# Will this change to a Trainium2 kernel pass its check?

The kernel runs 3 model parts in a row (aimv2, helium, llama1b) on the 8 cores of one Trainium2 chip. It is written with Tile and Bass and kept as a source tree under src/, which a build step joins into one file. The check builds it, runs it in the instruction-level simulator with the race detector on, and compares the outputs with a reference. The source before the change passes.

## The change

~~~diff
--- a/src/aimv2/loads.py
+++ b/src/aimv2/loads.py
@@ -18,15 +18,18 @@
 def load_own(k, p):
     own = k.ins["aimv2_x"][:, ds(k.pid * P, P)].rearrange("(t p) c -> p t c", p=P)
     k.nc.gpsimd.dma_start(p.xs[:], own)
-def load_rest(k, p):
+def load_up(k, p):
     ins = k.ins
-    down = ins["aimv2_w_down"]
-    k.stream.load("load_mlp", [
+    k.stream.load("load_up", [
         (p.wo, p.wo[:], ins["aimv2_w_o"][:, :].rearrange("(k p) c -> p k c", p=P)),
         (p.wg, p.wg[:], ins["aimv2_w_gate"][:, :].rearrange("(k p) c -> p k c", p=P)),
         (p.wu, p.wu[:], ins["aimv2_w_up"][:, :].rearrange("(k p) c -> p k c", p=P)),
+        *gains.loads(k, k.gains.second, gains.SECOND),
+    ])
+def load_down(k, p, after):
+    down = k.ins["aimv2_w_down"]
+    k.stream.load("load_down", [
         (p.wd, p.wd[:, 0:2, :], down[0 : 2 * P, :].rearrange("(k p) c -> p k c", p=P)),
         (p.wd, p.wd[0:96, 2, :], down[2 * P :, :]),
-        *gains.loads(k, k.gains.second, gains.SECOND),
-    ])
+    ], after=after)
 
--- a/src/aimv2/mlp_down.py
+++ b/src/aimv2/mlp_down.py
@@ -5,7 +5,7 @@
 def run(k, p, t):
     nc = k.nc
     k.pe.wait(p.at["turned", t])
-    for g, (lane, copy) in enumerate(((k.act, nc.scalar.copy), (k.dve, nc.vector.tensor_copy))):
+    for g, (lane, copy) in enumerate(((k.dve, nc.vector.tensor_copy), (k.act, nc.scalar.copy))):
         bank = k.bank[AIMV2.down[t][g]]
         k.take(k.pe, AIMV2.down[t][g])
         for i in range(4):
--- a/src/aimv2/project.py
+++ b/src/aimv2/project.py
@@ -10,11 +10,10 @@
     n = k.pe.add(nc.tensor.matmul(out, p.xs[:, t, :], k.consts.ident[:], start=False, stop=True))
     k.pe.over(p.wo, p.mixR[t], p.xs)
     k.dve.wait(n)
-    n = k.dve.add(nc.vector.tensor_copy(p.x1s[t][:], out))
+    k.dve.add(nc.vector.tensor_copy(p.x1s[t][:], out))
     k.dve.over(p.x1s[t])
-    k.act.wait(n)
-    k.give(k.act.add(nc.scalar.copy(p.x1f[t][:], out)), number)
-    k.act.over(bank, p.x1f[t])
+    k.give(k.dve.add(nc.vector.tensor_copy(p.x1f[t][:], out)), number)
+    k.dve.over(bank, p.x1f[t])
 def send(k, p, t):
     k.exchange.gather(p.x1R[t][:], p.x1s[t][:], "R p c -> S p R c")
 
--- a/src/common/lanes.py
+++ b/src/common/lanes.py
@@ -5,6 +5,12 @@
     lane: "Lane"
     section: int
     n: int
+def flat(marks):
+    for m in marks:
+        if isinstance(m, tuple):
+            yield from flat(m)
+        elif m is not None:
+            yield m
 class Lane:
     def __init__(self, tc, engine, name):
         self.engine, self.sem = engine, tc.alloc_semaphore(name)
@@ -16,9 +22,12 @@
         self.n += 1
         return Mark(self, self.section, self.n)
     def wait(self, *marks):
-        for m in marks:
-            if m is not None and m.section == self.section:
-                self.engine.wait_ge(m.lane.sem, m.n)
+        last = {}
+        for m in flat(marks):
+            if m.section == self.section and m.n > last.get(m.lane.sem.num, m).n - 1:
+                last[m.lane.sem.num] = m
+        for m in last.values():
+            self.engine.wait_ge(m.lane.sem, m.n)
     def over(self, *tensors):
         self.done.setdefault((self.sem, self.n), []).extend(t[:] for t in tensors)
 class Lanes:
--- a/src/helium/loads.py
+++ b/src/helium/loads.py
@@ -1,15 +1,20 @@
 from src.common.stream import pieces
 from src.common.types import P
 from src.helium.config import HEADS
-def load_front(k, b, half, after):
-    ins, loads = k.ins, []
+def rows(k, b, half, names):
     w, first = ((b.wqkv, 0), (b.wtwin, 1024))[half]
-    for c, n, name in ((0, HEADS * P, "helium_w_q"), (HEADS * P, P, "helium_w_k"), (HEADS * P + P, P, "helium_w_v")):
-        src = ins[name][first : first + 1024, :].rearrange("(k p) c -> p k c", p=P)
-        loads.append((w, w[:, :, c : c + n], src))
-    if half:
-        for raw, name in ((b.cosn, "helium_cos"), (b.sinn, "helium_sin")):
-            loads.append((raw, raw[:], ins[name][:, :].rearrange("(t p) c -> p t c", p=P)))
+    loads = []
+    for c, n, name in ((0, HEADS * P, "q"), (HEADS * P, P, "k"), (HEADS * P + P, P, "v")):
+        if name in names:
+            src = k.ins[f"helium_w_{name}"][first : first + 1024, :].rearrange("(k p) c -> p k c", p=P)
+            loads.append((w, w[:, :, c : c + n], src))
+    return loads
+def load_queries(k, b):
+    k.stream.load("load_queries", rows(k, b, 0, "q"))
+def load_front(k, b, after):
+    loads = rows(k, b, 0, "kv") + rows(k, b, 1, "qkv")
+    for raw, name in ((b.cosn, "helium_cos"), (b.sinn, "helium_sin")):
+        loads.append((raw, raw[:], k.ins[name][:, :].rearrange("(t p) c -> p t c", p=P)))
     k.stream.load("load_helium", loads, after=after)
 def load_back(k, b, after):
     src = k.ins["helium_w_o"][:, :].rearrange("(k p) c -> p k c", p=P)
--- a/src/llama1b/loads.py
+++ b/src/llama1b/loads.py
@@ -1,10 +1,11 @@
 from src.common.stream import pieces
 from src.common.types import P
 from src.llama1b.config import FIRST, HEAD, HEADS, KT, SEQS
-def load_cache(k, c, which, after):
+def load_cache(k, c, which, halves, after):
     tensor, name = {"k": (c.kc, "llama1b_k_past"), "v": (c.vc, "llama1b_v_past")}[which]
     src = k.ins[name][:, 0, :, :].rearrange("b (p t) e -> p b t e", p=P)
-    k.stream.load("load_cache", pieces(tensor, tensor[:], src, 8), after=after)
+    both = pieces(tensor, tensor[:], src, SEQS // 2)
+    k.stream.load("load_cache", [both[i] for i in halves], after=after)
 def load_front(k, c, after):
     ins, loads = k.ins, []
     for first, n, name in ((0, HEADS * HEAD, "q"), (HEADS * HEAD, HEAD, "k"), ((HEADS + 1) * HEAD, HEAD, "v")):
--- a/src/schedule.py
+++ b/src/schedule.py
@@ -45,7 +45,7 @@
     return [
         (a_loads.load_entry, a),
         (consts.first,), CUT,
-        (a_loads.load_index,), (a_loads.load_rest, a), (h_loads.load_front, b, 0, []),
+        (a_loads.load_index,), (a_loads.load_up, a), (h_loads.load_queries, b),
         (warm, 7, 4), (turn, a, 0), (copy, a, 0, dve), (squares, a, 0), (warm, 7, 3), CUT,
         (gains.turn, 7, 1), CUT,
         (turn, a, 1), (copy, a, 1, dve), (squares, a, 1), (turn, a, 2), (copy, a, 2, dve), (squares, a, 2),
@@ -73,12 +73,12 @@
         (project, a, 1), (send_x1, a, 1), gain(dve, a.wg, range(3)), (mix, a, 0), (send_mix, a, 0),
         (project, a, 2), (send_x1, a, 2), gain(dve, a.wg, range(3, 8)), gain(act, a.wu, range(2)),
         (project, a, 3), (send_x1, a, 3), gain(dve, a.wu, range(4, 8)), gain(act, a.wu, range(2, 4)), (warm, 4, 4),
-        (sq, a, 1, dve), (h_loads.load_front, b, 1, [a.sq[1]]), (h_loads.load_back, b, [a.sq[1]]),
+        (sq, a, 1, dve), (a_loads.load_down, a, [a.x1R[1]]), (h_loads.load_front, b, [a.x1R[1]]),
         (up, a, 1, 0), (sums, a, 1), (roots, a, 1), (up, a, 1, 1), (activate, a, 1), (project, a, 0), (send_x1, a, 0),
-        (sq, a, 2, dve), (up, a, 2, 0), (sums, a, 2), (roots, a, 2), (turn, a, 1), (warm, 2, 1), (down, a, 1), (send_down, a, 1),
+        (sq, a, 2, dve), (up, a, 2, 0), (turn, a, 1), (sums, a, 2), (roots, a, 2), (down, a, 1), (send_down, a, 1),
         (up, a, 2, 1), (activate, a, 2), (sq, a, 3, act), add_up(0, 1),
-        (up, a, 3, 0), (sums, a, 3), (roots, a, 3), (turn, a, 2), (down, a, 2), (send_down, a, 2),
-        (a_fold.run, a, 1), (a_fold.send, a, 1), add_up(2, 3, 4, 5, 6, 7),
+        (up, a, 3, 0), (sums, a, 3), (roots, a, 3), (turn, a, 2),
+        (a_fold.run, a, 1), (a_fold.send, a, 1), (down, a, 2), (send_down, a, 2), add_up(2, 3, 4, 5, 6, 7),
         (up, a, 3, 1), (sq, a, 0, act), (h_weights.angles, b), (activate, a, 3),
         (up, a, 0, 0), (sums, a, 0), (roots, a, 0), (up, a, 0, 1),
     ]
@@ -93,17 +93,18 @@
     def mix(t):
         return [(h_att.mix, b, t, 0), (h_att.mix, b, t, 1), (h_att.send, b, t)]
     return [
-        *front(0)[:1], (l_loads.load_cache, c, "k", [b.sq[0]]), (l_loads.load_front, c, [b.sq[0]]), *front(0)[1:],
+        *front(0)[:1], (h_loads.load_back, b, [a.zR[0]]), (l_loads.load_front, c, [a.zR[0]]),
+        (l_loads.load_cache, c, "k", [0], [a.zR[0]]), *front(0)[1:],
         (fold, a, 2), (send_z, a, 2), (a_up.activate, a, 0), *rotate(0), (turn, a, 3), (warm, 2, 1),
         (scores, b, 0, 0), (scores, b, 0, 1), (warm, 2, 2), (weights, b, 0, 0), (warm, 2, 1), (weights, b, 0, 1), (turn, a, 0),
         (warm, 2, 2), *mix(0),
-        (down, a, 3), (send_down, a, 3), *front(1), (warm, 2, 10),
-        (h_project.run, b, 0), (l_enter.pick, b, c), (l_enter.send, c),
-        (fold, a, 3), (send_z, a, 3), *rotate(1), keys[0], (scores, b, 1, 0), (scores, b, 1, 1), keys[1],
+        (down, a, 3), (send_down, a, 3), *front(1), *keys[:2], (warm, 2, 4),
+        (h_project.run, b, 0), (l_loads.load_cache, c, "k", [1], [b.mixR[0]]), (l_enter.pick, b, c), (l_enter.send, c),
+        (fold, a, 3), (send_z, a, 3), *rotate(1), keys[2], (scores, b, 1, 0), (scores, b, 1, 1), keys[3],
         (a_fold.rows, a, 1), (a_fold.rows, a, 2), (warm, 2, 2),
-        (l_enter.gain, c), (l_loads.load_cache, c, "v", [c.xg]), (l_loads.load_back, c, [c.xg]),
+        (l_enter.gain, c), (l_loads.load_cache, c, "v", [0, 1], [c.xR]), (l_loads.load_back, c, [c.xR]),
         (l_qkv.products, c, 0), (l_enter.sums, c), (l_enter.roots, c), (weights, b, 1, 0), (weights, b, 1, 1),
-        (l_qkv.products, c, 1), (l_qkv.tables, c), (l_qkv.rotate, c), *mix(1), *keys[2:], (a_fold.rows, a, 3),
+        (l_qkv.products, c, 1), (l_qkv.tables, c), (l_qkv.rotate, c), *mix(1), (a_fold.rows, a, 3),
         (l_scores.spread, c), *front(2)[:4], (l_scores.scores, c), (outputs.send_first, a, b), (outputs.store_first, a, b),
         *front(2)[4:], (l_scores.weights, c), (down, a, 0), (send_down, a, 0),
         (h_norm.tables, b, 2), (h_qkv.swap, b, 2), (h_qkv.values, b, 2), (l_mix.turn, c),
~~~

## Review

The diff regroups loads and moves them in the list, swaps the lanes of mlp_down, drops a wait in project and rewrites Lane.wait. Where are stream.load, take and give defined?

~~~text
$ grep -rnE 'def (load|take|give|wait|over|add|gather|pieces|put|section|cut|run_all)\b|stream\.load|class ' src
src/aimv2/plan.py:57:class Plan(Places):
src/aimv2/loads.py:13:    k.stream.load("load_gains", first, queue="scalar")
src/aimv2/loads.py:14:    k.stream.load("load_entry", rows + projections)
src/aimv2/loads.py:24:    k.stream.load("load_mlp", [
src/common/arena.py:28:class Arena:
src/common/gains.py:5:class Gains:
src/common/core.py:5:class Core(Lanes):
src/common/core.py:15:    def take(self, lane, *names):
src/common/core.py:24:    def give(self, mark, *names):
src/common/stream.py:3:class Stream:
src/common/stream.py:9:    def load(self, name, loads, queue="sync", after=()):
src/common/stream.py:25:def pieces(tensor, dst, src, step):
src/common/lanes.py:4:class Mark:
src/common/lanes.py:8:class Lane:
src/common/lanes.py:14:    def add(self, inst):
src/common/lanes.py:18:    def wait(self, *marks):
src/common/lanes.py:22:    def over(self, *tensors):
src/common/lanes.py:24:class Lanes:
src/common/lanes.py:35:    def section(self, name):
src/common/consts.py:21:class Consts:
src/common/places.py:3:class Places:
src/common/exchange.py:7:class Exchange:
src/common/exchange.py:21:    def gather(self, received, sent, pattern):
src/build.py:43:class Module:
src/build.py:112:            self.edit(n.lineno, line.index(n.name.encode(), line.index(b"class " if isinstance(n, ast.ClassDef) else b"def ", n.col_offset) + 4), n.name, self.prefix + n.name)
src/build.py:158:def load(name):
src/llama1b/plan.py:45:class Plan(Places):
src/llama1b/loads.py:7:    k.stream.load("load_cache", pieces(tensor, tensor[:], src, 8), after=after)
src/llama1b/loads.py:16:    k.stream.load("load_llama1b", loads, after=after)
src/llama1b/loads.py:19:    k.stream.load("load_llama1b_o", pieces(c.wo, c.wo[:], src, 8), after=after)
src/helium/plan.py:36:class Plan(Places):
src/helium/loads.py:13:    k.stream.load("load_helium", loads, after=after)
src/helium/loads.py:16:    k.stream.load("load_helium_o", pieces(b.wo, b.wo[:], src, 8), after=after)
~~~

The grep named the shared machinery: src/common/stream.py, core.py, lanes.py, exchange.py, places.py and arena.py. What is the text of src/common/lanes.py?

~~~text
$ grep -rnE '^' src/common/lanes.py
1:from contextlib import contextmanager
2:from dataclasses import dataclass
3:@dataclass(frozen=True)
4:class Mark:
5:    lane: "Lane"
6:    section: int
7:    n: int
8:class Lane:
9:    def __init__(self, tc, engine, name):
10:        self.engine, self.sem = engine, tc.alloc_semaphore(name)
11:        self.n, self.section, self.done = 0, 0, None
12:    def begin(self, section, done):
13:        self.n, self.section, self.done = 0, section, done
14:    def add(self, inst):
15:        inst.then_inc(self.sem, 1)
16:        self.n += 1
17:        return Mark(self, self.section, self.n)
18:    def wait(self, *marks):
19:        for m in marks:
20:            if m is not None and m.section == self.section:
21:                self.engine.wait_ge(m.lane.sem, m.n)
22:    def over(self, *tensors):
23:        self.done.setdefault((self.sem, self.n), []).extend(t[:] for t in tensors)
24:class Lanes:
25:    def __init__(self, tc):
26:        nc = tc.nc
27:        self.tc, self.sections = tc, 0
28:        self.touched = {}
29:        self.pe = Lane(tc, nc.tensor, "pe")
30:        self.act = Lane(tc, nc.scalar, "act")
31:        self.dve = Lane(tc, nc.vector, "dve")
32:        self.pool = Lane(tc, nc.gpsimd, "pool")
33:        self.all = (self.pe, self.act, self.dve, self.pool)
34:    @contextmanager
35:    def section(self, name):
36:        self.sections += 1
37:        self.touched.clear()
38:        done = {}
39:        for lane in self.all:
40:            lane.begin(self.sections, done)
(45 lines in all)
~~~

The grep placed Stream.load at line 9 of src/common/stream.py and showed no body. How does load use after, and on which queue?

~~~text
$ cat -n src/common/stream.py | sed -n '1,40p'
1	RING = 12
2	WINDOW = 3
3	class Stream:
4	    def __init__(self, tc):
5	        self.tc, self.nc = tc, tc.nc
6	        self.ring = [tc.alloc_semaphore(f"load{i}") for i in range(RING)]
7	        self.total = [0] * RING
8	        self.next = 0
9	    def load(self, name, loads, queue="sync", after=()):
10	        done, count, engine, window = {}, {}, getattr(self.nc, queue), WINDOW if after else 0
11	        with self.tc.tile_critical(name=name, done=done):
12	            if after:
13	                engine.keepalive_nop([engine.lower_ap(t[:]) for t in after])
14	                done[self.ring[self.next % RING], 16] = [t[:] for t in after]
15	            listed = {(self.next + j) % RING for j in range(len(loads))}
16	            for tensor, dst, src in loads:
17	                i, behind = self.next % RING, (self.next - window) % RING
18	                if window:
19	                    engine.wait_ge(self.ring[behind], count.get(behind, 0 if behind in listed else self.total[behind]))
20	                self.next += 1
21	                count[i] = count.get(i, 0) + 16
22	                self.total[i] += 16
23	                engine.dma_start(dst, src).then_inc(self.ring[i], 16)
24	                done.setdefault((self.ring[i], count[i]), []).append(tensor[:])
25	def pieces(tensor, dst, src, step):
26	    n = dst.shape[1]
27	    return [(tensor, dst[:, i : min(i + step, n)], src[:, i : min(i + step, n)]) for i in range(0, n, step)]
~~~

With after given, Stream.load waits on ring[behind] for self.total when behind is outside the listed loads; after also sets a done entry of 16. Where does tile_critical stand in lib/concourse?

~~~text
$ grep -rnE 'def tile_critical|critical.*(sem|done|clear)|(sem|done).*critical|keepalive_nop' lib/concourse
(library or docs, not printed)
~~~

The grep placed tile_critical at line 849 of lib/concourse/tile_rust.pyi and a note on waiting for it at line 673. What does the description say on done and on clearing of its semaphores?

~~~text
$ cat -n lib/concourse/tile_rust.pyi | sed -n '845,924p'
(library or docs, not printed)
~~~

The stub gave only the signature of tile_critical and did not show how done or clearing works; that stays open. Where do the loads stand in the lists of src/schedule.py?

~~~text
$ cat -n src/schedule.py | sed -n '36,115p'
36	        c = l_plan.Plan(k.arena, b.work_end, b.receive_end)
37	        k.gains = gains.Gains(k.arena, k.consts.end, arena.CONSTS_END)
38	        with exchange.opened(tc, a.received + b.received + c.received, 32) as k.exchange, tc.manual_schedule():
39	            play(k, "enter", enter(k, a, b, c))
40	            play(k, "aimv2", aimv2(k, a, b, c))
41	            play(k, "helium", helium(k, a, b, c))
42	def enter(k, a, b, c):
43	    dve = k.dve
44	    turn, copy, squares = a_norm.turn, a_norm.copy, a_norm.squares
45	    return [
46	        (a_loads.load_entry, a),
47	        (consts.first,), CUT,
48	        (a_loads.load_index,), (a_loads.load_rest, a), (h_loads.load_front, b, 0, []),
49	        (warm, 7, 4), (turn, a, 0), (copy, a, 0, dve), (squares, a, 0), (warm, 7, 3), CUT,
50	        (gains.turn, 7, 1), CUT,
51	        (turn, a, 1), (copy, a, 1, dve), (squares, a, 1), (turn, a, 2), (copy, a, 2, dve), (squares, a, 2),
52	        (turn, a, 3), (copy, a, 3, dve), (squares, a, 3), (warm, 7, 1), (a_norm.roots, a),
53	        (a_loads.load_own, a),
54	        (consts.rest,), CUT,
55	    ]
56	def aimv2(k, a, b, c):
57	    act, dve = k.act, k.dve
58	    scores, exponents, weights, copy, mix, send_mix = a_att.scores, a_att.exponents, a_att.weights, a_att.copy, a_att.mix, a_att.send
59	    project, send_x1 = a_project.run, a_project.send
60	    gain = lambda lane, w, tiles: (a_up.gains, a, lane, w, tiles)
61	    add_up = lambda *tiles: (h_weights.add_up, b, tiles)
62	    sq, up, sums, roots = a_up.squares, a_up.products, a_up.sums, a_up.roots
63	    activate, turn, down, send_down = a_up.activate, a_up.turn, a_down.run, a_down.send
64	    queries, keys, values = a_qkv.copy_queries, a_qkv.copy_keys, a_qkv.copy_values
65	    return [
66	        (a_qkv.gains, a, dve, range(8)), (a_norm.diagonals, a), (a_qkv.products, a),
67	        (queries, a, 1, 1), (keys, a), (queries, a, 2, 2), (values, a),
68	        (scores, a, 1), (scores, a, 2), (scores, a, 3), (exponents, a, 1), (queries, a, 0, 1), (scores, a, 0), (exponents, a, 2),
69	        (warm, 4, 2), (weights, a, 1), (exponents, a, 3), (warm, 5, 2), (copy, a, 1, dve), (mix, a, 1), (send_mix, a, 1),
70	        (weights, a, 2), (warm, 6, 1), (copy, a, 2, act), (exponents, a, 0), (mix, a, 2), (send_mix, a, 2),
71	        (weights, a, 3), (warm, 5, 2), (copy, a, 3, dve), (mix, a, 3), (send_mix, a, 3),
72	        (gains.turn, 4, 2), (weights, a, 0), (warm, 6, 1), (copy, a, 0, act), (warm, 4, 5),
73	        (project, a, 1), (send_x1, a, 1), gain(dve, a.wg, range(3)), (mix, a, 0), (send_mix, a, 0),
74	        (project, a, 2), (send_x1, a, 2), gain(dve, a.wg, range(3, 8)), gain(act, a.wu, range(2)),
75	        (project, a, 3), (send_x1, a, 3), gain(dve, a.wu, range(4, 8)), gain(act, a.wu, range(2, 4)), (warm, 4, 4),
76	        (sq, a, 1, dve), (h_loads.load_front, b, 1, [a.sq[1]]), (h_loads.load_back, b, [a.sq[1]]),
77	        (up, a, 1, 0), (sums, a, 1), (roots, a, 1), (up, a, 1, 1), (activate, a, 1), (project, a, 0), (send_x1, a, 0),
78	        (sq, a, 2, dve), (up, a, 2, 0), (sums, a, 2), (roots, a, 2), (turn, a, 1), (warm, 2, 1), (down, a, 1), (send_down, a, 1),
79	        (up, a, 2, 1), (activate, a, 2), (sq, a, 3, act), add_up(0, 1),
80	        (up, a, 3, 0), (sums, a, 3), (roots, a, 3), (turn, a, 2), (down, a, 2), (send_down, a, 2),
81	        (a_fold.run, a, 1), (a_fold.send, a, 1), add_up(2, 3, 4, 5, 6, 7),
82	        (up, a, 3, 1), (sq, a, 0, act), (h_weights.angles, b), (activate, a, 3),
83	        (up, a, 0, 0), (sums, a, 0), (roots, a, 0), (up, a, 0, 1),
84	    ]
85	def helium(k, a, b, c):
86	    scores, weights, keys = h_att.scores, h_att.weights, l_cache.steps(k, c)
87	    turn, down, send_down, fold, send_z = a_up.turn, a_down.run, a_down.send, a_fold.run, a_fold.send
88	    def front(t):
89	        return [(h_norm.squares, a, b, t), (h_qkv.products, a, b, t, 0), (h_norm.sums, b, t), (h_norm.roots, b, t),
90	                (h_qkv.products, a, b, t, 1), (h_qkv.rounded, b, t)]
91	    def rotate(t):
92	        return [(h_norm.tables, b, t), (h_qkv.swap, b, t), (h_qkv.values, b, t), (h_qkv.rotate, b, t), (h_project.own_columns, a, b, t)]
93	    def mix(t):
94	        return [(h_att.mix, b, t, 0), (h_att.mix, b, t, 1), (h_att.send, b, t)]
95	    return [
96	        *front(0)[:1], (l_loads.load_cache, c, "k", [b.sq[0]]), (l_loads.load_front, c, [b.sq[0]]), *front(0)[1:],
97	        (fold, a, 2), (send_z, a, 2), (a_up.activate, a, 0), *rotate(0), (turn, a, 3), (warm, 2, 1),
98	        (scores, b, 0, 0), (scores, b, 0, 1), (warm, 2, 2), (weights, b, 0, 0), (warm, 2, 1), (weights, b, 0, 1), (turn, a, 0),
99	        (warm, 2, 2), *mix(0),
100	        (down, a, 3), (send_down, a, 3), *front(1), (warm, 2, 10),
101	        (h_project.run, b, 0), (l_enter.pick, b, c), (l_enter.send, c),
102	        (fold, a, 3), (send_z, a, 3), *rotate(1), keys[0], (scores, b, 1, 0), (scores, b, 1, 1), keys[1],
103	        (a_fold.rows, a, 1), (a_fold.rows, a, 2), (warm, 2, 2),
104	        (l_enter.gain, c), (l_loads.load_cache, c, "v", [c.xg]), (l_loads.load_back, c, [c.xg]),
105	        (l_qkv.products, c, 0), (l_enter.sums, c), (l_enter.roots, c), (weights, b, 1, 0), (weights, b, 1, 1),
106	        (l_qkv.products, c, 1), (l_qkv.tables, c), (l_qkv.rotate, c), *mix(1), *keys[2:], (a_fold.rows, a, 3),
107	        (l_scores.spread, c), *front(2)[:4], (l_scores.scores, c), (outputs.send_first, a, b), (outputs.store_first, a, b),
108	        *front(2)[4:], (l_scores.weights, c), (down, a, 0), (send_down, a, 0),
109	        (h_norm.tables, b, 2), (h_qkv.swap, b, 2), (h_qkv.values, b, 2), (l_mix.turn, c),
110	        (h_qkv.rotate, b, 2), (h_project.own_columns, a, b, 2), (warm, 4, 2),
111	        (l_mix.values, c), (l_mix.lift, c), (l_mix.send, c), (scores, b, 2, 0), (scores, b, 2, 1), (warm, 4, 2),
112	        (weights, b, 2, 0), (weights, b, 2, 1), *mix(2), (h_project.run, b, 1), (fold, a, 0), (a_fold.rows, a, 0),
113	        (l_project.run, b, c), (warm, 2, 8), (h_project.run, b, 2),
114	        (outputs.send_last, a, b, c), (outputs.store_last, a, b, c),
115	    ]
~~~

The lists showed loads and keys[2:] standing between engine steps, while the body of play stays unread. Where does play live?

~~~text
$ cat -n src/schedule.py | sed -n '1,36p'
1	from contextlib import ExitStack
2	from src import outputs
3	from src.aimv2 import attention as a_att
4	from src.aimv2 import fold as a_fold
5	from src.aimv2 import loads as a_loads
6	from src.aimv2 import mlp_down as a_down
7	from src.aimv2 import mlp_up as a_up
8	from src.aimv2 import norm as a_norm
9	from src.aimv2 import plan as a_plan
10	from src.aimv2 import project as a_project
11	from src.aimv2 import qkv as a_qkv
12	from src.common import arena, consts, exchange, gains
13	from src.common.core import Core
14	from src.common.play import CUT, play
15	from src.common.warm import warm
16	from src.helium import attention as h_att
17	from src.helium import loads as h_loads
18	from src.helium import norm as h_norm
19	from src.helium import plan as h_plan
20	from src.helium import project as h_project
21	from src.helium import qkv as h_qkv
22	from src.helium import weights as h_weights
23	from src.llama1b import cache as l_cache
24	from src.llama1b import enter as l_enter
25	from src.llama1b import loads as l_loads
26	from src.llama1b import mix as l_mix
27	from src.llama1b import plan as l_plan
28	from src.llama1b import project as l_project
29	from src.llama1b import qkv as l_qkv
30	from src.llama1b import scores as l_scores
31	def run(tc, ins, outs):
32	    with ExitStack() as stack:
33	        k = Core(tc, ins, outs, stack)
34	        a = a_plan.Plan(k.arena)
35	        b = h_plan.Plan(k.arena, a.receive_end)
36	        c = l_plan.Plan(k.arena, b.work_end, b.receive_end)
~~~

The lines showed the imports, the start of run and that play lives in src/common/play.py; its body stays open. The change loads kc in two halves and moves the keys steps. Which part of kc, which PSUM banks and which lanes does each step of src/llama1b/cache.py use, and how many steps are there?

~~~text
$ cat -n src/llama1b/cache.py | sed -n '1,60p'
1	from src.common.arena import LLAMA1B, wide
2	from src.common.types import P
3	from src.llama1b.config import HEAD, TILES
4	BANKS = LLAMA1B.keys
5	def turn(k, c, first, number, lane, copy):
6	    nc, bank = k.nc, k.bank[number]
7	    k.take(k.pe, number)
8	    out = wide(bank)[:].rearrange("p (j t c) -> p j t c", j=2, t=TILES)
9	    for j in range(2):
10	        for t in range(TILES):
11	            for s in range(2):
12	                keys = c.kc[:, 2 * (first + j) + s, t, :]
13	                inst = nc.tensor.transpose(out[s * HEAD : (s + 1) * HEAD, j, t, :], keys, k.consts.ident[:])
14	    n = k.pe.add(inst)
15	    k.pe.over(c.kc)
16	    lane.wait(n)
17	    dst = c.keysT[:, first : first + 2, :].rearrange("p j (t c) -> p j t c", t=TILES)
18	    c.at["keys", first] = k.give(lane.add(copy(dst, out)), number)
19	    lane.over(bank, c.keysT)
20	def steps(k, c):
21	    act, dve = (k.act, k.nc.scalar.copy), (k.dve, k.nc.vector.tensor_copy)
22	    return [(turn, c, 2 * i, BANKS[i % 2], *(act, dve)[i % 2]) for i in range(4)]
~~~

There are four steps; steps 0 and 1 read sequences 0 to 7 and steps 2 and 3 read 8 to 15 of kc, with banks LLAMA1B.keys alternating and act and dve copying. Which bank numbers do LLAMA1B.keys, AIMV2.down and the neighbours in the order hold, and where does the arena set tiles?

~~~text
$ cat -n src/common/arena.py | sed -n '1,80p'
1	from types import SimpleNamespace
2	from src.common.types import BF16, F32, P
3	SLAB = 207 * 1024
4	BANKS = 8
5	K = 1024
6	ENTRY, ENTRY_KEYS, ENTRY_END = 0, 16 * K, 24 * K
7	WEIGHTS1, WEIGHTS1_END = 24 * K, 49 * K
8	WORK1, WORK1_END = 49 * K, 88 * K
9	SOFTMAX1 = WORK1
10	HEADS1 = WORK1 + 8 * K
11	HIDDEN1, HIDDEN1_END = WORK1 + 12 * K, WORK1 + 12 * K + 7040
12	DOWN1 = WORK1_END - 11 * K
13	WEIGHTS2, WEIGHTS2_END = 88 * K, 112 * K
14	TWIN2, TWIN2_END = WEIGHTS2 + 8 * K, WEIGHTS2 + 16 * K
15	WORK2, WORK2_END = 112 * K, 132 * K
16	CONSTS, CONSTS_END = 132 * K, 136 * K
17	RECEIVE, RECEIVE_END = 136 * K, 206 * K
18	assert RECEIVE_END <= SLAB
19	AIMV2 = SimpleNamespace(
20	    rows=(0, 1, 2, 3), q=4, k=5, v=6, table=7,
21	    scores=(0, 1, 2, 3), weights=(4, 7), mix=(5, 6), project=(0, 1, 2, 3),
22	    gate=(6, 4, 6, 4), up=(7, 5, 7, 5), hidden=(0, 1), down=((4, 5), (2, 3), (2, 3), (2, 3)), fold=(4, 2, 2, 2),
23	)
24	HELIUM = SimpleNamespace(
25	    norm=(0, 1), raw=(4, 4, 6), swapped=(5, 5, 7), scores=((4, 5), (4, 5), (6, 7)), weights=(0, 1), project=(2, 5, 4),
26	)
27	LLAMA1B = SimpleNamespace(chain=3, qkv=2, past=2, values=2, keys=(6, 7))
28	class Arena:
29	    def __init__(self, nc, stack):
30	        self.nc = nc
31	        self.slab = stack.enter_context(nc.sbuf_tensor("slab", [P, SLAB // 2], BF16))
32	        self.base = nc.sbuf_base - SLAB
33	        self.bank = [stack.enter_context(nc.psum_tensor(f"bank{i}", [P, 512], F32)) for i in range(BANKS)]
34	        self.used = {}
35	    def place(self, name, shape, dtype, at, end=SLAB):
36	        size = 2 if dtype == BF16 else 4
37	        for n in shape[1:]:
38	            size *= n
39	        assert at % 64 == 0 and at + size <= end, (name, at, size, end)
40	        tensor = self.nc.alloc_sbuf_tensor_at(name, list(shape), dtype, offset=self.base + at)
41	        self.used[name] = (at, at + size)
42	        return tensor, -(-(at + size) // 64) * 64
43	    def lay(self, places, at, end, prefix=""):
44	        out = {}
45	        for name, (shape, dtype) in places.items():
46	            out[name], at = self.place(prefix + name, shape, dtype, at, end)
47	        return out, at
48	def wide(bank):
49	    return bank.bitcast(BF16)
~~~

Keys use banks 6 and 7; helium step 1 uses raw 4, swapped 5, scores 4 and 5, project 5, so banks stay apart there. Hazards: ring semaphores reused once after loses the order behind sq[1]; x1f moving from act to dve; early wd and wo reads. How does play run steps?

~~~text
$ cat -n src/common/play.py | sed -n '1,80p'
1	CUT = "cut"
2	OUTSIDE = ("send", "store", "load")
3	def play(k, name, steps):
4	    inside, count = [], 0
5	    def flush():
6	        nonlocal count
7	        if inside:
8	            with k.section(f"{name}{count}"):
9	                for fn, *args in inside:
10	                    fn(k, *args)
11	            inside.clear()
12	            count += 1
13	    for step in steps:
14	        if step == CUT:
15	            flush()
16	        elif step[0].__name__.split("__")[-1].startswith(OUTSIDE):
17	            flush()
18	            step[0](k, *step[1:])
19	        else:
20	            inside.append(step)
21	    flush()
~~~

Sections end at each load, send and store, and Lane.wait skips marks of other sections. Writing keysT earlier is a possible overlap hazard. Where does src/llama1b/plan.py place keysT and kc?

~~~text
$ cat -n src/llama1b/plan.py | sed -n '1,80p'
1	from src.common import arena
2	from src.common.places import Places
3	from src.common.types import BF16, CORES, F32, P
4	from src.llama1b.config import COLUMNS, FIRST, HEAD, HEADS, KT, OUT, PAIRS, PAST, ROWS, SEQS, TILES
5	CACHE = {
6	    "kc": ([P, SEQS, TILES, HEAD], BF16),
7	    "vc": ([P, SEQS, TILES, HEAD], BF16),
8	    "keysT": ([P, PAIRS, PAST], BF16),
9	}
10	FRONT_A = {"wqkv0": ([P, FIRST, COLUMNS], BF16)}
11	FRONT_B = {"wqkv1": ([P, KT - FIRST, COLUMNS], BF16)}
12	BACK = {"wo": ([P, KT, OUT], BF16)}
13	EARLY = {
14	    "cosn": ([SEQS, 32], BF16),
15	    "sinn": ([SEQS, 32], BF16),
16	    "xs": ([P, 2, SEQS], BF16),
17	}
18	FRONT = {
19	    "cosf": ([SEQS, 2, 32], F32),
20	    "sinf": ([SEQS, 2, 32], F32),
21	    "raw": ([SEQS, COLUMNS], F32),
22	    "turnA": ([SEQS, HEADS + 1, HEAD], F32),
23	    "turnB": ([SEQS, HEADS + 1, HEAD], F32),
24	    "turned": ([SEQS, HEADS + 1, HEAD], BF16),
25	    "spread": ([P, PAIRS * (ROWS + 8)], BF16),
26	    "knew": ([P, SEQS], BF16),
27	    "vnew": ([SEQS, HEAD], BF16),
28	}
29	TAIL = {
30	    "sq": ([P, KT, SEQS], BF16),
31	    "xg": ([P, KT, SEQS], BF16),
32	    "weights": ([ROWS, PAST + SEQS], BF16),
33	    "weightsT": ([P, TILES, ROWS], BF16),
34	    "ownT": ([SEQS, ROWS], BF16),
35	    "mixT": ([HEAD, ROWS], BF16),
36	    "mixs": ([P, 2, SEQS], BF16),
37	    "ys": ([SEQS, OUT], BF16),
38	    "mean": ([SEQS, 1], F32),
39	    "r": ([SEQS, 1], F32),
40	    "nmax": ([ROWS, 3], F32),
41	    "rsum": ([ROWS, 3], F32),
42	    "rinv": ([ROWS, 1], F32),
43	}
44	RECEIVE = {"xR": ([P, CORES, 2, SEQS], BF16), "mixR": ([P, CORES, 2, SEQS], BF16), "yN": ([SEQS, CORES, OUT], BF16)}
45	class Plan(Places):
46	    def __init__(self, arena_, work_at, receive_at):
47	        super().__init__(arena_, "l_")
48	        self.at = {}
49	        self.lay(CACHE, arena.ENTRY, arena.ENTRY_END)
50	        self.lay(FRONT_A, arena.TWIN2, arena.TWIN2_END)
51	        self.lay(FRONT_B, arena.WEIGHTS1, arena.WEIGHTS1 + 6 * arena.K)
52	        self.lay(BACK, arena.RECEIVE, arena.RECEIVE + 8 * arena.K)
53	        self.lay(EARLY, work_at, arena.WORK2_END)
54	        self.lay(FRONT, arena.HIDDEN1, arena.HIDDEN1_END)
55	        self.lay(TAIL, self.receive(RECEIVE, receive_at, arena.RECEIVE_END), arena.SLAB)
56	    def w_tile(self, i):
57	        return self.wqkv[0][:, i, :] if i < FIRST else self.wqkv[1][:, i - FIRST, :]
~~~

CACHE is laid from ENTRY: kc, vc and keysT at 8 KiB each if PAST is 512, and keysT would then start at ENTRY_KEYS, 16 KiB. Which other tiles does src/ lay in ENTRY or ENTRY_KEYS, and how is zR indexed and written? Late users of a tile there decide the early keysT writes.

~~~text
$ grep -rnE 'ENTRY|= \{"|zR|arena\.(WORK|WEIGHTS|TWIN|DOWN|HEADS|SOFTMAX)|def first|p\.x1f|turned|b\.mixR' src
src/main.py:5:    spec = {"aimv2_w_down": (EIGHT, None)}
src/aimv2/norm.py:8:    p.at["turned", t] = k.pe.add(matmul.turn_blocks(k.nc, out, p.x[t], k.consts.ident, matmul.even_blocks(KT)))
src/aimv2/norm.py:13:    lane.wait(p.at["turned", t])
src/aimv2/project.py:16:    k.give(k.act.add(nc.scalar.copy(p.x1f[t][:], out)), number)
src/aimv2/project.py:17:    k.act.over(bank, p.x1f[t])
src/aimv2/plan.py:5:ENTRY = {
src/aimv2/plan.py:11:TURNED = {"hT": ([P, KT, TOKENS], BF16)}
src/aimv2/plan.py:54:    **per(TILES - 1, "zR", [P, CORES, P], BF16),
src/aimv2/plan.py:61:        self.lay(ENTRY, arena.ENTRY, arena.ENTRY_KEYS)
src/aimv2/plan.py:62:        self.lay(TURNED, arena.ENTRY_KEYS, arena.ENTRY_END)
src/aimv2/plan.py:63:        self.lay(SQUARES, arena.ENTRY_KEYS, arena.ENTRY_END)
src/aimv2/plan.py:64:        self.lay(WEIGHTS, arena.WEIGHTS1, arena.WEIGHTS1_END)
src/aimv2/plan.py:65:        self.lay(SOFTMAX, arena.SOFTMAX1, arena.HEADS1)
src/aimv2/plan.py:66:        self.lay(HEADS, arena.HEADS1, arena.HIDDEN1)
src/aimv2/plan.py:68:        self.lay(WORK, arena.HIDDEN1_END, arena.DOWN1)
src/aimv2/plan.py:69:        self.lay(DOWN, arena.DOWN1, arena.WORK1_END)
src/aimv2/fold.py:11:    p.at["folded", t] = n = k.dve.add(nc.vector.tensor_tensor(p.ys[t][:], out, p.x1f[t][:], ALU.add))
src/aimv2/fold.py:13:    k.dve.over(bank, p.x1f[t], p.ys[t])
src/aimv2/fold.py:15:    k.exchange.gather(p.zR[t - 1][:], p.ys[t][:], "R p c -> S p R c")
src/aimv2/attention.py:17:    p.at["turned", t] = attention.turn(k, number, TOKENS, p.P[t], p.rsum[t], p.rinv[t], p.at["powered", t])
src/aimv2/attention.py:20:    p.at["copied", t] = attention.copy(k, number, TOKENS, p.PT[t], p.at["turned", t], lane)
src/aimv2/mlp_down.py:7:    k.pe.wait(p.at["turned", t])
src/aimv2/mlp_up.py:65:    p.at["turned", t] = k.give(k.act.add(nc.scalar.copy(p.hidT[t][0:96, 2, :], out[0:96, 2, :])), TURN[i])
src/common/arena.py:6:ENTRY, ENTRY_KEYS, ENTRY_END = 0, 16 * K, 24 * K
src/common/consts.py:29:def first(k):
src/common/attention.py:12:def turned(bank, keys):
src/common/attention.py:21:    n = k.pe.add(matmul.turn_blocks(k.nc, turned(bank, keys), weights, k.consts.ident, matmul.even_blocks(keys // P)))
src/common/attention.py:27:    src, dst = turned(bank, keys), out[:, 0 : keys // P, :]
src/llama1b/mix.py:18:    c.at["weights turned"] = k.give(dve.add(nc.vector.tensor_copy(c.weightsT[:], past)), BANK)
src/llama1b/mix.py:24:    pe.wait(c.at["weights turned"], c.at["vnew"])
src/llama1b/plan.py:10:FRONT_A = {"wqkv0": ([P, FIRST, COLUMNS], BF16)}
src/llama1b/plan.py:11:FRONT_B = {"wqkv1": ([P, KT - FIRST, COLUMNS], BF16)}
src/llama1b/plan.py:12:BACK = {"wo": ([P, KT, OUT], BF16)}
src/llama1b/plan.py:24:    "turned": ([SEQS, HEADS + 1, HEAD], BF16),
src/llama1b/plan.py:44:RECEIVE = {"xR": ([P, CORES, 2, SEQS], BF16), "mixR": ([P, CORES, 2, SEQS], BF16), "yN": ([SEQS, CORES, OUT], BF16)}
src/llama1b/plan.py:49:        self.lay(CACHE, arena.ENTRY, arena.ENTRY_END)
src/llama1b/plan.py:50:        self.lay(FRONT_A, arena.TWIN2, arena.TWIN2_END)
src/llama1b/plan.py:51:        self.lay(FRONT_B, arena.WEIGHTS1, arena.WEIGHTS1 + 6 * arena.K)
src/llama1b/plan.py:53:        self.lay(EARLY, work_at, arena.WORK2_END)
src/llama1b/scores.py:14:            inst = nc.tensor.transpose(out[s * HEAD : (s + 1) * HEAD, h, :], c.turned[:, h, :], ident[0:SEQS, 0:SEQS])
(57 lines in all)
~~~

The grep showed ENTRY_KEYS holding the aimv2 layouts TURNED and SQUARES, zR laid as TILES - 1 tiles written as zR[t - 1], so zR[0] is the fold of tile 1, and x1f read by dve under its own done entry. Semaphore reuse in the ring, and the new cut between h_project.run and pick, stay open. Does the check accept the changed kernel?

## Verdict

1. Altered: load positions and gates, project and mlp_down lanes, wait deduplication, keys steps. play.py cuts sections at each load, send and store.
2. Lane.wait keeps the largest count per semaphore within its section, so no wait weakens.
3. x1f moves to dve. send_x1 cuts the section, and fold.py lines 11 to 13 read it later on dve; the over entry names bank and x1f. Bank release follows both dve copies.
4. keysT is written earlier. CACHE begins at ENTRY; the aimv2 TURNED and SQUARES layouts lie at ENTRY_KEYS. The squares steps stand in aimv2, before the keys steps; the inner users of those layouts were not read. Banks 6 and 7 are apart from raw 4, swapped 5, scores 4 and 5, project 2 and 5.
5. kc halves: cache.py steps 0 and 1 read sequences 0 to 7, steps 2 and 3 read 8 to 15; each stands after its load.
6. Gates: fold.py line 15 makes zR[0] the send of tile 1, before load_back. x1R[1], mixR[0] and xR names follow their sends in the list, so a cycle is unlikely.
7. Open, weighing most: x1R[1] may precede the gain steps that wait for wg and wu, while later ring loads can reuse those semaphores. Tile likely orders reuse of done semaphores. Also open: what over entries h_project.run gives pick across the new cut; likely sufficient. Outcome: likely passes.

Forecast: passes.

## The check

~~~text
tile_stack_aimv2_helium_llama1b.py: 45 modules, 1561 lines
Relative error of output 0 in the simulator: 3.678e-03
Relative error of output 1 in the simulator: 5.906e-03
Relative error of output 2 in the simulator: 7.337e-03
1 passed
~~~

## What the pass rests on

The check answered yes: the changed kernel passed, with relative errors of 3.678e-03, 5.906e-03 and 7.337e-03. Splitting kc makes the place of keys[2] and keys[3] after the second half's load decisive. How do the changed lines of src/schedule.py stand around the two kc loads and the four keys steps?

~~~text
$ cat -n src/schedule.py | sed -n '95,108p'
95	    return [
96	        *front(0)[:1], (h_loads.load_back, b, [a.zR[0]]), (l_loads.load_front, c, [a.zR[0]]),
97	        (l_loads.load_cache, c, "k", [0], [a.zR[0]]), *front(0)[1:],
98	        (fold, a, 2), (send_z, a, 2), (a_up.activate, a, 0), *rotate(0), (turn, a, 3), (warm, 2, 1),
99	        (scores, b, 0, 0), (scores, b, 0, 1), (warm, 2, 2), (weights, b, 0, 0), (warm, 2, 1), (weights, b, 0, 1), (turn, a, 0),
100	        (warm, 2, 2), *mix(0),
101	        (down, a, 3), (send_down, a, 3), *front(1), *keys[:2], (warm, 2, 4),
102	        (h_project.run, b, 0), (l_loads.load_cache, c, "k", [1], [b.mixR[0]]), (l_enter.pick, b, c), (l_enter.send, c),
103	        (fold, a, 3), (send_z, a, 3), *rotate(1), keys[2], (scores, b, 1, 0), (scores, b, 1, 1), keys[3],
104	        (a_fold.rows, a, 1), (a_fold.rows, a, 2), (warm, 2, 2),
105	        (l_enter.gain, c), (l_loads.load_cache, c, "v", [0, 1], [c.xR]), (l_loads.load_back, c, [c.xR]),
106	        (l_qkv.products, c, 0), (l_enter.sums, c), (l_enter.roots, c), (weights, b, 1, 0), (weights, b, 1, 1),
107	        (l_qkv.products, c, 1), (l_qkv.tables, c), (l_qkv.rotate, c), *mix(1), (a_fold.rows, a, 3),
108	        (l_scores.spread, c), *front(2)[:4], (l_scores.scores, c), (outputs.send_first, a, b), (outputs.store_first, a, b),
~~~

Another point is which tiles of ENTRY held the bytes of kc's second half before its load. What do the ENTRY entries of src/aimv2/plan.py hold, and in which order are they laid?

~~~text
$ cat -n src/aimv2/plan.py | sed -n '1,72p'
1	from src.aimv2.config import HIDDEN, KT, TILES, TOKENS
2	from src.common import arena
3	from src.common.places import Places, per
4	from src.common.types import BF16, CORES, F32, P
5	ENTRY = {
6	    **per(TILES, "x", [P, KT * P], BF16),
7	    **per(2, "junk", [P, KT * P], BF16),
8	    "diag": ([P, 2, TILES, P], BF16),
9	    "table": ([P, TOKENS], F32),
10	}
11	TURNED = {"hT": ([P, KT, TOKENS], BF16)}
12	SQUARES = per(TILES, "sq", [P, KT, P], BF16)
13	WEIGHTS = {
14	    "w1a": ([P, KT // 2, 3, P], BF16),
15	    "w1b": ([P, KT // 2, 3, P], BF16),
16	    "wo": ([P, KT, P], BF16),
17	    "wg": ([P, KT, HIDDEN], BF16),
18	    "wu": ([P, KT, HIDDEN], BF16),
19	    "wd": ([P, 3, KT * P], BF16),
20	}
21	SOFTMAX = {**per(TILES, "P", [P, TOKENS], BF16), **per(TILES, "PT", [P, TILES, P], BF16)}
22	HEADS = {
23	    "qT": ([P, TOKENS], BF16),
24	    "kT": ([P, TOKENS], BF16),
25	    "v": ([P, TILES, P], BF16),
26	}
27	ROWS = {
28	    **per(2, "tanh", [P, HIDDEN], F32),
29	    **per(2, "gate", [P, HIDDEN], F32),
30	    **per(2, "hid", [P, HIDDEN], BF16),
31	}
32	WORK = {
33	    "xs": ([P, TILES, P], BF16),
34	    **per(TILES, "mixs", [P, P], BF16),
35	    **per(TILES, "x1f", [P, P], F32),
36	    **per(TILES, "x1s", [P, P], BF16),
37	    **per(TILES, "ys", [P, P], BF16),
38	    **per(TILES, "yn", [P, P], BF16),
39	    "ssq": ([P, TILES], F32),
40	    "r": ([P, TILES], F32),
41	    "rb": ([P, 2, TILES], BF16),
42	    **per(TILES, "nmax", [P, 1], F32),
43	    **per(TILES, "rsum", [P, 1], F32),
44	    **per(TILES, "rinv", [P, 1], F32),
45	    **per(TILES, "mean", [P, 1], F32),
46	    **per(TILES, "rh", [P, 1], F32),
47	    **per(TILES, "c", [P, 1], F32),
48	}
49	DOWN = {**per(TILES, "dns", [P, KT, P], BF16), **per(TILES, "hidT", [P, 3, P], BF16)}
50	RECEIVE = {
51	    **per(TILES, "mixR", [P, CORES, P], BF16),
52	    **per(TILES, "x1R", [P, CORES, P], BF16),
53	    **per(TILES, "dnR", [P, CORES, P], BF16),
54	    **per(TILES - 1, "zR", [P, CORES, P], BF16),
55	    **per(TILES, "yN", [P, CORES, P], BF16),
56	}
57	class Plan(Places):
58	    def __init__(self, arena_):
59	        super().__init__(arena_, "a_")
60	        self.at = {}
61	        self.lay(ENTRY, arena.ENTRY, arena.ENTRY_KEYS)
62	        self.lay(TURNED, arena.ENTRY_KEYS, arena.ENTRY_END)
63	        self.lay(SQUARES, arena.ENTRY_KEYS, arena.ENTRY_END)
64	        self.lay(WEIGHTS, arena.WEIGHTS1, arena.WEIGHTS1_END)
65	        self.lay(SOFTMAX, arena.SOFTMAX1, arena.HEADS1)
66	        self.lay(HEADS, arena.HEADS1, arena.HIDDEN1)
67	        self.lay(ROWS, arena.HIDDEN1, arena.HIDDEN1_END)
68	        self.lay(WORK, arena.HIDDEN1_END, arena.DOWN1)
69	        self.lay(DOWN, arena.DOWN1, arena.WORK1_END)
70	        self.receive_end = self.receive(RECEIVE, arena.RECEIVE, arena.RECEIVE_END)
~~~

Line 102 loads kc's second half; keys[:2] stands ahead of it at line 101, keys[2] and keys[3] follow at line 103. ENTRY of src/aimv2/plan.py lays the x tiles first, so x likely lies under kc. Does the check refuse keys[2] when it stands ahead of the second load?

keys[2] and keys[3], which transpose sequences 8 to 15, stand after load_cache with half 1 at line 102 of src/schedule.py. With keys[2] moved to line 101, the tensor engine should read sequences 8 to 11 of kc before that load, where the bytes were likely last written through an aimv2 x tile, so the check should report a bad read.

~~~diff
--- a/src/schedule.py
+++ b/src/schedule.py
@@ -98,9 +98,9 @@
         (fold, a, 2), (send_z, a, 2), (a_up.activate, a, 0), *rotate(0), (turn, a, 3), (warm, 2, 1),
         (scores, b, 0, 0), (scores, b, 0, 1), (warm, 2, 2), (weights, b, 0, 0), (warm, 2, 1), (weights, b, 0, 1), (turn, a, 0),
         (warm, 2, 2), *mix(0),
-        (down, a, 3), (send_down, a, 3), *front(1), *keys[:2], (warm, 2, 4),
+        (down, a, 3), (send_down, a, 3), *front(1), *keys[:3], (warm, 2, 4),
         (h_project.run, b, 0), (l_loads.load_cache, c, "k", [1], [b.mixR[0]]), (l_enter.pick, b, c), (l_enter.send, c),
-        (fold, a, 3), (send_z, a, 3), *rotate(1), keys[2], (scores, b, 1, 0), (scores, b, 1, 1), keys[3],
+        (fold, a, 3), (send_z, a, 3), *rotate(1), (scores, b, 1, 0), (scores, b, 1, 1), keys[3],
         (a_fold.rows, a, 1), (a_fold.rows, a, 2), (warm, 2, 2),
         (l_enter.gain, c), (l_loads.load_cache, c, "v", [0, 1], [c.xR]), (l_loads.load_back, c, [c.xR]),
         (l_qkv.products, c, 0), (l_enter.sums, c), (l_enter.roots, c), (weights, b, 1, 0), (weights, b, 1, 1),
~~~

Bad read: the simulator should stop at a transpose in turn of src/llama1b/cache.py, because the second half of kc is not yet written through kc; the message should name kc and likely an aimv2 x tile.

~~~text
tile_stack_aimv2_helium_llama1b.py: 45 modules, 1561 lines
Relative error of output 0 in the simulator: 3.678e-03
Relative error of output 1 in the simulator: 5.906e-03
Relative error of output 2 in the simulator: 1.070e-01
E   AssertionError: relative error 1.069732e-01 > 2e-2 in output 2
E   assert 0.10697316635576487 < 0.02
1 failed
~~~

## Why

In src/llama1b/cache.py, keys steps 0 and 1 transpose sequences 0 to 7 of kc, steps 2 and 3 sequences 8 to 15. The changed src/schedule.py lists keys[2] and keys[3] after the load of kc's second half, and the check passed. With keys[2] alone moved ahead of that load, the error of output 2 rose from 7.337e-03 to 1.070e-01, while outputs 0 and 1 kept theirs. The runs do not isolate the gates, the ring semaphores or the lane changes.

The verdict was right, but the try forecast a bad read that stops the simulator. In fact the run finished and the comparison with the reference failed; the output does not show why no bad read was reported.

In these runs the outputs held where each keys step was listed after the load of the sequences it reads, and output 2 failed where keys[2] was listed ahead of it.

Read before the verdict: src/common/stream.py:1-40, lib/concourse/tile_rust.pyi:845-924, src/schedule.py:36-115, src/schedule.py:1-36, src/llama1b/cache.py:1-60, src/common/arena.py:1-80, src/common/play.py:1-80, src/llama1b/plan.py:1-80.
